# Will this change to a Trainium2 kernel pass its check?

The kernel runs 3 model parts in a row (gptneo, yuan, nllbd) on the 8 cores of one Trainium2 chip. It is written with Tile and Bass and kept as a source tree under src/, which a build step joins into one file. The check builds it, runs it in the instruction-level simulator with the race detector on, and compares the outputs with a reference. The source before the change passes.

## The change

~~~diff
--- a/src/nllbd/load.py
+++ b/src/nllbd/load.py
@@ -14,7 +14,7 @@
     out = [(k.at["mem"][:, :, :], k.ins["nllbd_mem"][:, :].rearrange("(p a) c -> p a c", a=3), None)]
     return out + [(k.at[n][:, :, :], tiles(k, n), None) for n in ("w_ck", "w_cv")]
 def loads(k):
-    out = [(k.at["w_att"][:, i, :, :], tiles(k, n), ("sc_pe", 2)) for i, n in enumerate(("w_q", "w_k", "w_v", "w_cq"))]
+    out = [(k.at["w_att"][:, i, :, :], tiles(k, n), ("got_mix", 16)) for i, n in enumerate(("w_q", "w_k", "w_v", "w_cq"))]
     for u, n, gate in ((0, "w_o", "got_y1"), (1, "w_co", "got_mix3")):
         src = k.ins[f"nllbd_{n}"][:, :].rearrange("(t p) n -> p t n", p=128)
         out += [(k.at["w_out"][:, u, t : t + 2, :], src[:, t : t + 2, :], (gate, 16)) for t in (0, 2, 4, 6)]
--- a/src/schedule.py
+++ b/src/schedule.py
@@ -20,7 +20,9 @@
     stream.batch(k, "small", load.small(k), k.act)
     stream.feed(k, 0, load.up(k) + load.down(k) + nllbd_load.memory(k))
     stream.feed(k, yuan.W_LOADS, yuan_load.projections(k), ahead=2)
-    stream.feed(k, yuan.KEY_LOADS, yuan_load.keys(k) + yuan_load.values(k))
+    keys_values = yuan_load.keys(k) + yuan_load.values(k)
+    stream.feed(k, yuan.KEY_LOADS, keys_values[:4], ahead=2)
+    stream.feed(k, yuan.KEY_LOADS + 4, keys_values[4:])
     stream.feed(k, nllbd.ATT_LOADS, nllbd_load.loads(k))
     consts.make(k)
     norm.emit(k)
@@ -65,7 +67,6 @@
     )
     merge.emit(k, 0, at["mixes3"], "got_mix3", [x])
     nllbd_norm.emit(k, 1, banks, [("merge_pe", 1), ("merge_pe", 2)])
-    merge.split(k)
     nllbd_project.cross(k)
     k.pe.wait_ge(sem["proj_act"], 3)
     vc = [at["vc"][:, j * 128 : j * 128 + 128] for j in range(3)]
@@ -73,6 +74,7 @@
         k, 1, at["qct"][:, :], at["kct"][:, :], vc, nllbd_vectors.own(k, "b_cv"), at["mixtc"][:, :], at["mixesc"][:, :, :],
         "got_mixc",
     )
+    merge.split(k)
     k.pe.wait_ge(sem["split"], 2)
     merge.emit(k, 1, at["mixesc"], "got_mixc", [at["x2hi"], at["x2lo"]])
     nllbd_norm.emit(k, 2, banks, [("merge_pe", 3), ("merge_pe", 4)])
--- a/src/yuan/load.py
+++ b/src/yuan/load.py
@@ -7,8 +7,8 @@
         out += [(k.at["w_qkv"][:, c, r : r + 4, :], src[:, r : r + 4, :], None) for r in (0, 4)]
     return out
 def keys(k):
-    past = blocks(k.ins["yuan_k_past"])
-    return [(k.at["kv"][:, n : n + 2, :], past[:, n : n + 2, :], None if n else ("got_y0t", 16)) for n in range(0, 32, 2)]
+    past, gates = blocks(k.ins["yuan_k_past"]), {0: ("up_pe", 2), 8: ("got_y0t", 16)}
+    return [(k.at["kv"][:, n : n + 2, :], past[:, n : n + 2, :], gates.get(n)) for n in range(0, 32, 2)]
 def values(k):
     past = blocks(k.ins["yuan_v_past"])
     return [(k.at["kv"][:, n : n + 2, :], past[:, n : n + 2, :], ("kt_pe", n + 2)) for n in range(0, 32, 2)]
~~~

## Review

The change alters gates of DMA loads, the batching of key loads and the place of merge.split. Which files lie in the source tree, so that the memory plan can be located?

~~~text
$ wc -l src/*
    1 src/NAME
  206 src/build.py
   73 src/common/arena.py
   11 src/common/bias.py
   30 src/common/consts.py
    6 src/common/exchange.py
   13 src/common/kit.py
   17 src/common/names.py
   19 src/common/norms.py
   11 src/common/pe.py
    3 src/common/softmax.py
   11 src/common/stream.py
    5 src/common/vectors.py
   14 src/gptneo/config.py
   27 src/gptneo/down.py
   33 src/gptneo/finish.py
   25 src/gptneo/load.py
   35 src/gptneo/norm.py
   33 src/gptneo/up.py
   13 src/main.py
   44 src/nllbd/attend.py
   18 src/nllbd/config.py
   21 src/nllbd/finish.py
   23 src/nllbd/load.py
   32 src/nllbd/memory.py
   29 src/nllbd/merge.py
   42 src/nllbd/mlp.py
   25 src/nllbd/norm.py
   33 src/nllbd/project.py
   25 src/nllbd/vectors.py
   95 src/schedule.py
   19 src/yuan/config.py
   21 src/yuan/keys.py
   20 src/yuan/load.py
   20 src/yuan/output.py
   30 src/yuan/project.py
   42 src/yuan/rotate.py
   17 src/yuan/scores.py
   38 src/yuan/soft.py
   25 src/yuan/values.py
   15 src/yuan/vectors.py
 1220 total
~~~

The listing showed 41 files, among them src/schedule.py and src/common/arena.py. In what order does src/schedule.py emit the streams and the compute parts?

~~~text
$ cat -n src/schedule.py | sed -n '1,80p'
1	from src.common import bias, consts, exchange, pe, stream
2	from src.gptneo import down, finish, load, norm, up
3	from src.nllbd import attend, memory, merge, mlp, project as nllbd_project
4	from src.nllbd import config as nllbd
5	from src.nllbd import finish as nllbd_finish
6	from src.nllbd import load as nllbd_load
7	from src.nllbd import norm as nllbd_norm
8	from src.nllbd import vectors as nllbd_vectors
9	from src.yuan import keys, output, project, rotate, scores, soft, values, vectors
10	from src.yuan import config as yuan
11	from src.yuan import load as yuan_load
12	def store(k):
13	    flat = [k.at[f"y{i}_all"][:, :, :].rearrange("p a c -> p (a c)") for i in range(3)]
14	    for f in range(4):
15	        k.act.dma_start(k.outs[0][f::4, :], flat[0][32 * f : 32 * f + 32, :])
16	    k.sp.dma_start(k.outs[2][:, :], flat[2])
17	    k.sp.dma_start(k.outs[1][:, :], flat[1])
18	def gptneo_layer(k):
19	    stream.batch(k, "rows", load.rows(k), k.act)
20	    stream.batch(k, "small", load.small(k), k.act)
21	    stream.feed(k, 0, load.up(k) + load.down(k) + nllbd_load.memory(k))
22	    stream.feed(k, yuan.W_LOADS, yuan_load.projections(k), ahead=2)
23	    stream.feed(k, yuan.KEY_LOADS, yuan_load.keys(k) + yuan_load.values(k))
24	    stream.feed(k, nllbd.ATT_LOADS, nllbd_load.loads(k))
25	    consts.make(k)
26	    norm.emit(k)
27	    stream.batch(k, "cos", yuan_load.small(k), k.pool)
28	    stream.batch(k, "small3", nllbd_load.small(k), k.pool)
29	    consts.later(k)
30	    up.emit(k)
31	    down.emit(k)
32	    vectors.emit(k)
33	    nllbd_vectors.emit(k)
34	    finish.emit(k)
35	    memory.emit(k)
36	def yuan_layer(k):
37	    project.emit(k)
38	    rotate.emit(k)
39	    bias.make(k)
40	    consts.causal(k, nllbd.NEG)
41	    stream.batch(k, "w_o", yuan_load.w_o(k), k.pool)
42	    exchange.gather(k, k.at["y0_all"][:, :, :], k.at["y0"][:, :], "got_y0")
43	    for n in range(34):
44	        if n < 32:
45	            keys.emit(k, n)
46	        if n >= 2:
47	            scores.emit(k, n - 2)
48	    soft.emit(k)
49	    values.emit(k)
50	    output.emit(k)
51	def nllbd_layer(k):
52	    at, sem = k.at, k.sem
53	    x = at["y1_all"][:, 0:4, :].rearrange("p a c -> p (a c)")
54	    banks = [k.bank[4][:, :], k.bank[5][:, :]]
55	    pe.warm(k, 0, 10, at["w_o"][:, 0:2, :].rearrange("p t n -> p (t n)"))
56	    k.pe.wait_ge(sem["got_y1"], exchange.ALL)
57	    k.pe.wait_ge(sem["causal"], 2)
58	    nllbd_norm.emit(k, 0, [x[:, 0:512], x[:, 512:1024]], [("got_y1", exchange.ALL)] * 2)
59	    nllbd_project.own(k)
60	    k.pe.wait_ge(sem["proj_act"], 2)
61	    k.pe.wait_ge(sem["proj_dve"], 1)
62	    attend.emit(
63	        k, 0, at["qkt"][:, 0:128], at["qkt"][:, 128:256], [at["v3"]], nllbd_vectors.own(k, "b_v"),
64	        at["mixt3"][:, :], at["mixes3"][:, :, :], "got_mix3",
65	    )
66	    merge.emit(k, 0, at["mixes3"], "got_mix3", [x])
67	    nllbd_norm.emit(k, 1, banks, [("merge_pe", 1), ("merge_pe", 2)])
68	    merge.split(k)
69	    nllbd_project.cross(k)
70	    k.pe.wait_ge(sem["proj_act"], 3)
71	    vc = [at["vc"][:, j * 128 : j * 128 + 128] for j in range(3)]
72	    attend.emit(
73	        k, 1, at["qct"][:, :], at["kct"][:, :], vc, nllbd_vectors.own(k, "b_cv"), at["mixtc"][:, :], at["mixesc"][:, :, :],
74	        "got_mixc",
75	    )
76	    k.pe.wait_ge(sem["split"], 2)
77	    merge.emit(k, 1, at["mixesc"], "got_mixc", [at["x2hi"], at["x2lo"]])
78	    nllbd_norm.emit(k, 2, banks, [("merge_pe", 3), ("merge_pe", 4)])
79	    merge.keep(k)
80	    nllbd_finish.own_columns(k)
~~~

The listing showed src/common/arena.py with 73 lines, which by its name likely holds the memory plan. Where are w_att, kv, x2hi, x2lo and the other tiles placed, and who shares their bytes?

~~~text
$ cat -n src/common/arena.py | sed -n '1,73p'
1	from math import prod
2	from src.common.names import BF16, F32
3	BASE, END = 16512, 229344
4	A = BASE
5	B = A + 65536
6	D = B + 65536
7	E = D + 24576
8	LANES = (
9	    (A, 65536, (("w_up", [128, 16, 1024], BF16), ("w_down", [128, 8, 2048], BF16))),
10	    (B + 40960, 24576, (
11	        ("x", [128, 2048], BF16), ("h", [128, 2048], BF16), ("ht", [128, 16, 128], BF16),
12	        ("hidt", [128, 8, 128], BF16), ("part", [128, 8, 256], BF16), ("parts", [128, 8, 256], BF16),
13	        ("b_up", [1, 1024], BF16),
14	    )),
15	    (B + 40960, 512, (("y0sq", [128, 256], BF16),)),
16	    (A, 65536, (("kv", [128, 32, 1024], BF16),)),
17	    (B, 65536, (("kt", [128, 32, 1024], BF16),)),
18	    (B, 2048, (("gb3", [6, 1024], BF16),)),
19	    (D, 24576, (("w_qkv", [128, 3, 8, 512], BF16),)),
20	    (B + 2048, 38912, (
21	        ("mem", [128, 3, 1024], BF16), ("memt", [128, 8, 384], BF16), ("w_ck", [128, 8, 128], BF16), ("w_cv", [128, 8, 128], BF16),
22	        ("gb_rows", [32, 128], BF16), ("x_own", [128, 256], BF16),
23	    )),
24	    (D, 24576, (("pick", [8, 8, 128], BF16), ("causal", [128, 128], BF16))),
25	    (B, 65536, (
26	        ("w_att", [128, 4, 8, 128], BF16), ("w_out", [128, 2, 8, 1024], BF16), ("w_up3", [128, 8, 512], BF16),
27	        ("w_down3", [128, 4, 1024], BF16),
28	    )),
29	    (A, 65536, (
30	        ("h3", [128, 1024], BF16), ("ht3", [128, 8, 128], BF16), ("stats3", [128, 2, 6], F32), ("mv3", [128, 2], F32),
31	        ("rstd3", [128, 1], F32), ("qkt", [128, 256], BF16), ("qct", [128, 128], BF16), ("v3", [128, 128], BF16),
32	        ("p3", [128, 2, 384], BF16), ("inv3", [128, 2, 128], BF16), ("pt3", [128, 2, 384], BF16), ("shift3", [128, 2], F32),
33	        ("tot3", [128, 2], F32), ("mixt3", [128, 128], BF16), ("mixtc", [128, 128], BF16), ("x2hi", [128, 1024], BF16), ("x2lo", [128, 1024], BF16),
34	        ("x3", [128, 1024], F32), ("hidt3", [128, 512], BF16), ("part3", [128, 8, 128], BF16), ("x3_own", [128, 128], F32),
35	        ("y2", [128, 128], BF16),
36	    )),
37	    (E, 8192, (*((f"turn{i}", [128, 256], F32) for i in (1, 2, 3, 4)),)),
38	    (E, 8192, (
39	        ("p0", [128, 128], F32), ("p1", [128, 128], F32), ("pn", [128, 256], BF16), ("pt", [128, 256], BF16),
40	        ("pd", [128, 8, 256], BF16),
41	    )),
42	    (E, 8192, (("y1_all", [128, 8, 256], BF16),)),
43	    (E + 8192, 16384, (("spread", [128, 8, 1024], BF16),)),
44	    (E + 8192, 16384, (
45	        ("mixes3", [128, 8, 128], BF16), ("mixesc", [128, 8, 128], BF16), ("parts3", [128, 8, 128], BF16),
46	        ("y2_all", [128, 8, 128], BF16),
47	    )),
48	    (E + 24576, END - E - 24576, (
49	        ("ident", [128, 128], BF16), ("perm", [128, 128], BF16), ("unperm", [128, 128], BF16), ("ones", [1, 128], BF16), ("mhalf", [128, 1], F32),
50	        ("gb", [128, 32], F32), ("b_down", [1, 256], BF16),
51	        ("g_next", [1, 256], BF16), ("turns", [1, 192], BF16), ("g_next32", [128, 2], F32), ("stats", [128, 4, 6], F32), ("mv", [128, 2], F32),
52	        ("rstd", [128, 1], F32), ("y0", [128, 256], BF16),
53	        ("msg0", [128, 129], F32), ("msgs0", [128, 8, 129], F32), ("y0_all", [128, 8, 256], BF16),
54	        ("w_o", [128, 16, 256], BF16), ("cos", [128, 128], F32), ("sin", [128, 64], F32),
55	        ("ms", [128, 1], F32), ("rs", [128, 1], F32), ("q16", [128, 256], BF16), ("v16", [128, 256], BF16),
56	        ("s_new", [128, 2], F32), ("p_new", [128, 2], F32), ("shift", [128, 2], F32), ("sum", [128, 2], F32), ("tot", [128, 2], F32),
57	        ("own8", [128, 8], F32), ("rsq", [128, 1], F32), ("diag0", [128, 128], BF16), ("diag1", [128, 128], BF16),
58	        ("mixt", [128, 256], BF16), ("mixes", [128, 8, 256], BF16), ("y1", [128, 256], BF16),
59	        ("gb3f", [128, 6, 8], F32), ("own3t", [128, 7], F32), ("up3t", [128, 4], F32),
60	        ("kct", [128, 384], BF16), ("vc", [128, 384], BF16), ("own3", [7, 128], BF16), ("wide3", [2, 1024], BF16), ("up3", [4, 128], BF16),
61	    )),
62	)
63	def spots():
64	    out = {}
65	    for base, room, tensors in LANES:
66	        at = base
67	        for name, shape, dtype in tensors:
68	            out[name] = (at, shape, dtype)
69	            at += -(-prod(shape[1:]) * (4 if dtype == F32 else 2) // 32) * 32
70	        assert at <= base + room, (tensors[0][0], at - base, room)
71	    return out
72	def place(nc, name, offset, shape, dtype):
73	    return nc.alloc_sbuf_tensor_at(name, shape, dtype, offset=offset)
~~~

The lane table places kv at A over w_up and w_down, and w_att at B over kt, and x2hi and x2lo in the lane at A over kv. Hazards: key loads over live w_up bytes, w_att gate got_mix, and the bank reads of merge.split moved behind cross and attend. What do split, emit and keep wait for and read?

~~~text
$ cat -n src/nllbd/merge.py | sed -n '1,29p'
1	from src.common import bias, exchange, pe
2	from src.common.names import ACT, LOAD, OP, RING
3	from src.nllbd import config
4	HALVES = slice(0, 512), slice(512, 1024)
5	def emit(k, u, mixes, arrived, x):
6	    at, sem = k.at, k.sem
7	    for n, cols in enumerate(HALVES):
8	        pairs = [bias.along_columns(k, at["wide3"], u, cols)] + [(at["ident"][:, :], part[:, cols]) for part in x]
9	        pe.chain(k, k.bank[4 + n][:, :], pairs, stop=False)
10	    pe.warm(k, 0, 8 - 2 * u, at["w_o"][:, 0:2, :].rearrange("p t n -> p (t n)"))
11	    k.pe.wait_ge(sem[arrived], exchange.ALL)
12	    for n, cols in enumerate(HALVES):
13	        for t in range(8):
14	            i = config.O_LOADS[u] + t // 2
15	            if n == 0 and t % 2 == 0:
16	                k.pe.wait_ge(sem[f"ring{i % RING}"], LOAD * (i // RING + 1))
17	            mm = pe.chain(k, k.bank[4 + n][:, :], [(mixes[:, t, :], at["w_out"][:, u, t, cols])], start=False, stop=t == 7)
18	        mm.then_inc(sem["merge_pe"], 1)
19	def split(k):
20	    at, sem = k.at, k.sem
21	    for n, cols in enumerate(HALVES):
22	        k.act.wait_ge(sem["merge_pe"], n + 1)
23	        k.act.activation(at["x2hi"][:, cols], k.bank[4 + n][:, :], ACT.Copy).then_inc(sem["split_act"], 1)
24	        k.dve.wait_ge(sem["split_act"], n + 1)
25	        k.dve.tensor_tensor(at["x2lo"][:, cols], k.bank[4 + n][:, :], at["x2hi"][:, cols], OP.subtract).then_inc(sem["split"], 1)
26	def keep(k):
27	    for n, cols in enumerate(HALVES):
28	        k.act.wait_ge(k.sem["merge_pe"], n + 3)
29	        k.act.activation(k.at["x3"][:, cols], k.bank[4 + n][:, :], ACT.Copy).then_inc(k.sem["keep"], 1)
~~~

The merge source fixes what split reads and writes. Next comes the code that split now follows. Which banks does project.cross write, and on which semaphores do its instructions wait and increment?

~~~text
$ cat -n src/nllbd/project.py | sed -n '1,33p'
1	from src.common.names import ACT, LOAD, OP, RING
2	from src.nllbd import config, norm, vectors
3	def own(k):
4	    at, sem = k.at, k.sem
5	    for i in range(config.ATT_LOADS, config.ATT_LOADS + 4):
6	        k.pe.wait_ge(sem[f"ring{i % RING}"], LOAD * (i // RING + 1))
7	    for n, t in enumerate(norm.ORDER):
8	        norm.wait_tile(k, 0, t)
9	        w, h = at["w_att"], at["ht3"][:, t, :]
10	        for c, (lhst, rhs) in enumerate(((w[:, 0, t, :], h), (w[:, 1, t, :], h), (h, w[:, 2, t, :]))):
11	            mm = k.pe.matmul(k.bank[c][:, 0:128], lhst, rhs, start=n == 0, stop=n == 7)
12	            if n == 7:
13	                mm.then_inc(sem["proj_pe"], 1)
14	    k.act.wait_ge(sem["proj_pe"], 1)
15	    k.act.activation(
16	        at["qkt"][:, 0:128], k.bank[0][:, 0:128], ACT.Identity, bias=vectors.own(k, "b_q"), scale=config.SCALE
17	    ).then_inc(sem["proj_act"], 1)
18	    k.dve.wait_ge(sem["proj_pe"], 2)
19	    k.dve.tensor_scalar(
20	        at["qkt"][:, 128:256], k.bank[1][:, 0:128], vectors.own(k, "b_k"), None, op0=OP.add
21	    ).then_inc(sem["proj_dve"], 1)
22	    k.act.wait_ge(sem["proj_pe"], 3)
23	    k.act.activation(at["v3"][:, :], k.bank[2][:, 0:128], ACT.Copy).then_inc(sem["proj_act"], 1)
24	def cross(k):
25	    at, sem = k.at, k.sem
26	    for n, t in enumerate(norm.ORDER):
27	        norm.wait_tile(k, 1, t)
28	        mm = k.pe.matmul(k.bank[0][:, 0:128], at["w_att"][:, 3, t, :], at["ht3"][:, t, :], start=n == 0, stop=n == 7)
29	    mm.then_inc(sem["proj_pe"], 1)
30	    k.act.wait_ge(sem["proj_pe"], 4)
31	    k.act.activation(
32	        at["qct"][:, :], k.bank[0][:, 0:128], ACT.Identity, bias=vectors.own(k, "b_cq"), scale=config.SCALE
33	    ).then_inc(sem["proj_act"], 1)
~~~

The second piece that split now follows is attend.emit with index 1. Which banks does it write, which engines does it use, and does any of its waits depend on split?

~~~text
$ cat -n src/nllbd/attend.py | sed -n '1,44p'
1	from src.common import exchange, pe, softmax
2	from src.common.names import ACT, OP
3	def emit(k, u, qt, kt, values, bias, mixt, mixes, arrived):
4	    at, sem, keys = k.at, k.sem, kt.shape[1]
5	    d, a, p0, d0, a0 = sem["at_dve"], sem["at_act"], 6 * u, 8 * u, 3 * u
6	    banks = (3, 0) if u == 0 else (3, 2)
7	    for h in range(2):
8	        rows, out = slice(64 * h, 64 * h + 64), k.bank[banks[h]][:, 0:keys]
9	        mm = pe.chain(k, out, [(qt[rows, :], kt[rows, :])], stop=u == 1, tile_position=(64 * h, 0))
10	        if u == 0:
11	            mm = pe.chain(k, out, [(at["ident"][:, :], at["causal"][:, :])], start=False)
12	        mm.then_inc(sem["at_pe"], 1)
13	    for h in range(2):
14	        shift, tot, scores = at["shift3"][:, h : h + 1], at["tot3"][:, h : h + 1], k.bank[banks[h]][:, 0:keys]
15	        k.dve.wait_ge(sem["at_pe"], p0 + h + 1)
16	        k.dve.reduce_max(shift, scores, axis=k.x_axis, negate=True).then_inc(d, 1)
17	        k.act.wait_ge(d, d0 + h + 1)
18	        softmax.exp(k, at["p3"][:, h, 0:keys], scores, shift, 1.0, tot, a)
19	    for h in range(2):
20	        tot = at["tot3"][:, h : h + 1]
21	        k.dve.wait_ge(a, a0 + h + 1)
22	        k.dve.reciprocal(tot, tot).then_inc(d, 1)
23	        k.dve.wait_ge(d, d0 + 2 * h + 3)
24	        k.dve.tensor_scalar(at["inv3"][:, h, :], at["ident"][:, :], tot, None, op0=OP.mult).then_inc(d, 1)
25	        k.pe.wait_ge(d, d0 + 2 * h + 4)
26	        for j in range(keys // 128):
27	            tile = k.bank[6 + h][:, j * 128 : j * 128 + 128]
28	            mm = k.pe.matmul(tile, at["p3"][:, h, j * 128 : j * 128 + 128], at["inv3"][:, h, :])
29	        mm.then_inc(sem["at_pe"], 1)
30	    k.act.wait_ge(sem["at_pe"], p0 + 3)
31	    k.act.activation(at["pt3"][:, 0, 0:keys], k.bank[6][:, 0:keys], ACT.Copy).then_inc(a, 1)
32	    k.dve.wait_ge(sem["at_pe"], p0 + 4)
33	    k.dve.tensor_copy(at["pt3"][:, 1, 0:keys], k.bank[7][:, 0:keys]).then_inc(d, 1)
34	    for h in range(2):
35	        if h == 0:
36	            k.pe.wait_ge(a, a0 + 3)
37	        else:
38	            k.pe.wait_ge(d, d0 + 7)
39	        pairs = [(v[:, 64 * h : 64 * h + 64], at["pt3"][:, h, j * 128 : j * 128 + 128]) for j, v in enumerate(values)]
40	        pe.chain(k, k.bank[1][64 * h : 64 * h + 64, 0:128], pairs, tile_position=(0, 64 * h)).then_inc(sem["at_pe"], 1)
41	    k.dve.wait_ge(sem["at_pe"], p0 + 6)
42	    k.dve.tensor_scalar(mixt, k.bank[1][:, 0:128], bias, None, op0=OP.add).then_inc(d, 1)
43	    k.pool.wait_ge(d, d0 + 8)
44	    exchange.gather(k, mixes, mixt, arrived)
~~~

The early key loads are gated by up_pe at 2 instead of got_y0t at 16. Where does gptneo up read w_up, and after which matmuls is up_pe incremented?

~~~text
$ cat -n src/gptneo/up.py | sed -n '1,33p'
1	from src.common.names import ACT, LOAD, RING
2	from src.gptneo import config
3	from src.gptneo.load import SMALL
4	def emit(k):
5	    at, sem = k.at, k.sem
6	    for t in range(16):
7	        i = config.UP_LOADS + t // 2
8	        k.pe.wait_ge(sem[f"ring{i % RING}"], LOAD * (i // RING + 1))
9	        if t // 4 % 2 == 0:
10	            k.pe.wait_ge(sem["n1_act"], t // 8 * 4 + t % 4 + 1)
11	        else:
12	            k.pe.wait_ge(sem["n1_dve"], 12 + t // 8 * 4 + t % 4 + 1)
13	        for j in range(8):
14	            k.pe.matmul(
15	                k.bank[4 + j // 4][:, j % 4 * 128 : j % 4 * 128 + 128],
16	                at["w_up"][:, t, j * 128 : j * 128 + 128], at["ht"][:, t, :],
17	                start=t == 0 and j % 4 == 0, stop=False, skip_group_check=True,
18	            )
19	    k.pe.wait_ge(sem["small"], 16 * SMALL)
20	    for j in range(8):
21	        mm = k.pe.matmul(
22	            k.bank[4 + j // 4][:, j % 4 * 128 : j % 4 * 128 + 128],
23	            at["b_up"][:, j * 128 : j * 128 + 128], at["ones"][:, :],
24	            start=False, stop=j % 4 == 3, skip_group_check=True,
25	        )
26	        if j % 4 == 3:
27	            mm.then_inc(sem["up_pe"], 1)
28	    for half in range(2):
29	        k.act.wait_ge(sem["up_pe"], half + 1)
30	        k.act.activation(
31	            at["hidt"][:, 4 * half : 4 * half + 4, :], k.bank[4 + half][:, :].rearrange("p (j n) -> p j n", j=4),
32	            ACT.Gelu_apprx_tanh,
33	        ).then_inc(sem["up_act"], 1)
~~~

up.emit lines 20 to 27 show up_pe incremented on the bias matmuls behind the w_up matmuls at lines 13 to 18. The got_mix gate at 16 is open: a remote arrival might meet it. Which semaphore does exchange.gather name, and how large is exchange.ALL?

~~~text
$ cat -n src/common/exchange.py | sed -n '1,6p'
1	ALL = 16
2	SENT = 16
3	def gather(k, out, src, sem):
4	    k.pool.remote_dma_broadcast_einops(out, src, k.sem[sem], k.sem["sent"], repeat="R p c -> S p R c")
5	def scatter(k, out, src, sem):
6	    k.pool.remote_dma_broadcast_einops(out, src, k.sem[sem], k.sem["sent"], rearrange="R p S c -> S p R c")
~~~

Next come the readers of kt, whose bytes w_att overlaps. Which engines read kt in scores and which instruction increments sc_pe?

~~~text
$ cat -n src/yuan/scores.py | sed -n '1,17p'
1	from src.yuan import rotate
2	def emit(k, n):
3	    at, sem = k.at, k.sem
4	    if n == 0:
5	        k.pe.wait_ge(sem["rot_dve"], rotate.SPREAD)
6	        k.pe.wait_ge(sem["qkv_act"], 1)
7	    k.pe.wait_ge(sem["kt_dve" if n % 2 else "kt_act"], n // 2 + 1)
8	    for h in range(2):
9	        for f in range(4):
10	            c = 2 * f + h
11	            mm = k.pe.matmul(
12	                k.bank[h][32 * f : 32 * f + 32, 0:128],
13	                at["spread"][:, 4 * h + f, n * 32 : n * 32 + 32], at["kt"][:, n, c * 128 : c * 128 + 128],
14	                start=n == 0, stop=n == 31, tile_position=(0, 32 * f),
15	            )
16	        if n == 31:
17	            mm.then_inc(sem["sc_pe"], 1)
~~~

scores.emit lines 8 to 17 show PE matmuls as kt readers, with sc_pe raised at block 31; exchange.gather names a semaphore, and line 1 of exchange.py sets ALL to 16. The got_mix gate against kt is open. The values stage reads kv and likely sends the mixes. How does it order its work before the gather that raises got_mix, and which loads does it wait for?

~~~text
$ cat -n src/yuan/values.py | sed -n '1,25p'
1	from src.common.names import ACT, LOAD, RING
2	from src.yuan import config, soft
3	def emit(k):
4	    at, sem = k.at, k.sem
5	    mix = k.bank[2][:, 0:256].rearrange("p (h g f) -> p g f h", h=2, f=4)
6	    k.pe.wait_ge(sem["soft_dve"], soft.EXPANDED)
7	    for g in range(32):
8	        i = config.VALUE_LOADS + g // 2
9	        k.pe.wait_ge(sem[f"ring{i % RING}"], LOAD * (i // RING + 1))
10	        for r in range(8):
11	            weights = at["pd"][:, :, r * 32 + g].rearrange("p (f h) -> p f h", h=2)
12	            k.pe.matmul(
13	                mix[:, g, :, :], at["kv"][:, g, r * 128 : r * 128 + 128], weights,
14	                start=g == 0 and r == 0, stop=False, skip_group_check=True,
15	            )
16	    k.pe.wait_ge(sem["qkv_act"], 1)
17	    k.pe.wait_ge(sem["soft_dve"], soft.DIAGONAL)
18	    for h in range(2):
19	        mm = k.pe.matmul(
20	            k.bank[2][:, h * 128 : h * 128 + 128], at["v16"][:, h * 128 : h * 128 + 128], at[f"diag{h}"][:, :],
21	            start=False, stop=h == 1, skip_group_check=True,
22	        )
23	    mm.then_inc(sem["pv_pe"], 1)
24	    k.act.wait_ge(sem["pv_pe"], 1)
25	    k.act.activation(at["mixt"][:, :], k.bank[2][:, 0:256], ACT.Copy).then_inc(sem["mix_act"], 1)
~~~

The got_mix gate remains open. Which line sends the mixes, with which semaphore and after which wait?

~~~text
$ cat -n src/yuan/output.py | sed -n '1,20p'
1	from src.common import exchange
2	from src.common.names import ACT
3	def emit(k):
4	    at, sem = k.at, k.sem
5	    k.pool.wait_ge(sem["mix_act"], 1)
6	    exchange.gather(k, at["mixes"][:, :, :], at["mixt"][:, :], "got_mix")
7	    k.pe.wait_ge(sem["w_o"], 16 * 4)
8	    k.pe.wait_ge(sem["qkv_act"], 1)
9	    acc = k.bank[3][:, 0:256]
10	    k.pe.matmul(acc, at["unperm"][:, :], at["y0"][:, :], start=True, stop=False)
11	    k.pe.wait_ge(sem["got_mix"], exchange.ALL)
12	    for t in range(16):
13	        mm = k.pe.matmul(
14	            acc, at["mixes"][:, t // 2, t % 2 * 128 : t % 2 * 128 + 128], at["w_o"][:, t, :], start=False, stop=t == 15
15	        )
16	    mm.then_inc(sem["o_pe"], 1)
17	    k.act.wait_ge(sem["o_pe"], 1)
18	    k.act.activation(at["y1"][:, :], acc, ACT.Copy).then_inc(sem["o_act"], 1)
19	    k.pool.wait_ge(sem["o_act"], 1)
20	    exchange.gather(k, at["y1_all"][:, :, :], at["y1"][:, :], "got_y1")
~~~

output.emit line 6 sends mixt under got_mix after mix_act, behind pv_pe. The old w_att gate was sc_pe at 2. Does soft wait for sc_pe at 2 before soft_dve reaches the counts that values waits for?

~~~text
$ cat -n src/yuan/soft.py | sed -n '1,38p'
1	from src.common import softmax
2	from src.common.names import ACT, OP
3	from src.yuan import rotate
4	EXPANDED, DIAGONAL = 17, 19
5	def emit(k):
6	    at, sem, d, a = k.at, k.sem, k.sem["soft_dve"], k.sem["soft_act"]
7	    col = lambda name, h: at[name][:, h : h + 1]
8	    scores = [k.bank[h][:, 0:128] for h in range(2)]
9	    k.dve.wait_ge(sem["rot_dve"], rotate.SCORE)
10	    for h in range(2):
11	        k.dve.wait_ge(sem["sc_pe"], h + 1)
12	        k.dve.reduce_max(col("shift", h), scores[h], axis=k.x_axis).then_inc(d, 1)
13	    for h in range(2):
14	        k.dve.wait_ge(d, h + 1)
15	        k.dve.tensor_scalar(col("shift", h), col("shift", h), col("s_new", h), -1.0, op0=OP.max, op1=OP.mult).then_inc(d, 1)
16	    for h in range(2):
17	        k.act.wait_ge(d, h + 3)
18	        softmax.exp(k, at[f"p{h}"][:, :], scores[h], col("shift", h), 1.0, col("sum", h), a)
19	        k.act.activation(col("p_new", h), col("s_new", h), ACT.Exp, bias=col("shift", h)).then_inc(a, 1)
20	    k.dve.wait_ge(a, 4)
21	    k.dve.tensor_tensor(at["tot"][:, :], at["sum"][:, :], at["p_new"][:, :], OP.add).then_inc(d, 1)
22	    k.dve.wait_ge(d, 5)
23	    k.dve.reciprocal(at["tot"][:, :], at["tot"][:, :]).then_inc(d, 1)
24	    k.dve.wait_ge(d, 6)
25	    for h in range(2):
26	        out = at["pn"][:, :].rearrange("p (r h s) -> p h r s", r=8, h=2)[:, h, :, :]
27	        k.dve.tensor_scalar(
28	            out, at[f"p{h}"][:, :].rearrange("p (r s) -> p r s", r=8), col("tot", h), None, op0=OP.mult
29	        ).then_inc(d, 1)
30	    k.dve.wait_ge(d, 8)
31	    k.dve.transpose(at["pt"][:, :], at["pn"][:, :]).then_inc(d, 1)
32	    k.dve.wait_ge(d, 9)
33	    for c in range(8):
34	        k.dve.tensor_scalar(at["pd"][:, c, :], at["pt"][:, :], at["own8"][:, c : c + 1], None, op0=OP.mult).then_inc(d, 1)
35	    for h in range(2):
36	        k.dve.tensor_scalar(
37	            at[f"diag{h}"][:, :], at["unperm"][:, :], col("p_new", h), col("tot", h), op0=OP.mult, op1=OP.mult
38	        ).then_inc(d, 1)
~~~

soft.py line 11 waits on DVE for sc_pe at 1 before soft_dve can rise to 1 and for sc_pe at 2 before it can rise past 1, and values.py line 6 waits for soft_dve at 17, so the sender's own scores precede its mixes. The remaining question for the run: do the race detector and the comparison accept the changed gates and the later split?

## Verdict

1. Key blocks 0 to 7 now load after up_pe 2, not got_y0t. They cover 8 * 2048 bytes of A, inside w_up (16 * 2048). up.py lines 13 to 27 put the w_up matmuls before up_pe. Block 8 is now gated by got_y0t.
2. The load queue cannot block: up_pe needs loads queued earlier; got_mix needs value loads queued earlier.
3. w_att covers kt blocks 0 to 3. sc_pe, soft.py line 11, values.py line 6, mix_act and output.py line 6 precede the own share of got_mix. That 16 includes the own share is likely, as output.py lines 11 to 16 read all slots after it.
4. The moved split reads banks 4 and 5; cross and attend use 0, 1, 2, 3, 6, 7. schedule line 76 still holds the PE before merge rewrites 4 and 5. Neither cross nor attend waits for split, so no cycle.
5. The weightiest risk is step 3; the exact detector rule stayed unread. Likely it passes.

Forecast: passes.

## The check

~~~text
tile_stack_gptneo_yuan_nllbd.py: 39 modules, 1056 lines
Relative error of output 0 in the simulator: 2.730e-03
Relative error of output 1 in the simulator: 3.980e-03
Relative error of output 2 in the simulator: 6.561e-03
1 passed
~~~

## What the pass rests on

The changed kernel passed with relative errors of 2.730e-03, 3.980e-03 and 6.561e-03, so the changed gates and the later split were accepted. The lines read name up_pe at 2 as the gate of key blocks 0 to 7 over w_up. Does the check fail when that gate alone is removed?

The SP wait for up_pe at 2 in src/yuan/load.py orders the DMA writes of kv blocks 0 to 7 behind the PE matmuls that read w_up in src/gptneo/up.py lines 13 to 18, since both tiles start at A. Without it, the ring waits order the key loads behind the w_up loads but not behind the PE reads. The race detector should report a kv write against a w_up read. The gate of block 8 stays.

~~~diff
--- a/src/yuan/load.py
+++ b/src/yuan/load.py
@@ -7,7 +7,7 @@
         out += [(k.at["w_qkv"][:, c, r : r + 4, :], src[:, r : r + 4, :], None) for r in (0, 4)]
     return out
 def keys(k):
-    past, gates = blocks(k.ins["yuan_k_past"]), {0: ("up_pe", 2), 8: ("got_y0t", 16)}
+    past, gates = blocks(k.ins["yuan_k_past"]), {8: ("got_y0t", 16)}
     return [(k.at["kv"][:, n : n + 2, :], past[:, n : n + 2, :], gates.get(n)) for n in range(0, 32, 2)]
 def values(k):
     past = blocks(k.ins["yuan_v_past"])
~~~

Data race: the race detector should raise RaceCondition for a kv key load on the SP queue against a PE matmul that reads w_up in src/gptneo/up.py, with no semaphore ordering the two.

~~~text
tile_stack_gptneo_yuan_nllbd.py: 39 modules, 1056 lines
E   concourse.bass_interp.WorkerRaceCondition: Worker process crashed during simulation: 1 (exit code 1), 2 (exit code 1), 3 (exit code 1), 4 (exit code 1), 5 (exit code 1), 6 (exit code 1), 7 (exit code 1), 8 (exit code 1)
E   Worker 1 raised bass_rust.RaceCondition: Single-core race (core 0)
E   WRITE(timed_kernel/kv_104) without proper synchronization with prior op READ(timed_kernel/w_up_94) which is PE instruction #18, but this WRITE is only synchronized with PE instructions through #0. The current op is SDMA packets on HWDGE queue of SP (qSPDynamicHW) engines 0,1,2,3,4,5,6,7,8,9,10,11,12,13,14,15 (#26 on engine 0).
E   Prior Instruction I-481 :  PE Matmult wait:S[n1_act]>=1 out=[dt.float32@bank4_set:[[512, 128], [1, 128]]] in=[dt.bfloat16@timed_kernel/ht_98_set:[[2048, 128], [1, 128]], dt.bfloat16@timed_kernel/w_up_94_set:[[16384, 128], [1, 128]]] start_tensor_calc=True stop_tensor_calc=False tile_size=(128, 128) tile_position=(0, 0)  layer=timed_kernel
E   Current Instruction I-260 :  SP DMACopy wait:S[ring0]>=64 out=[dt.bfloat16@timed_kernel/kv_104_set:[[32768, 128], [1024, 2], [1, 1024]]] in=[dt.bfloat16@yuan_k_past_set:[[1024, 128], [131072, 2], [1, 1024]]] queue=qSPDynamicHW mode=Copy oob_is_err=True cce_op=AluOpType.bypass single_packet=False ant_dge_precooked=True  update:S[ring2]+=16 layer=timed_kernel
E   Prior READ AP: PhysicalAccessPattern(ap=[[16384, 128], [1, 128]], offset=0, dtype=dt.bfloat16, dynamic_ap_info=None, memref='timed_kernel/w_up_94', memsetref='timed_kernel/w_up_94_set', shape_register=None, bass_ap=None)
E   Current WRITE AP: PhysicalAccessPattern(ap=[[32768, 128], [1024, 2], [1, 1024]], offset=0, dtype=dt.bfloat16, dynamic_ap_info=None, memref='timed_kernel/kv_104', memsetref='timed_kernel/kv_104_set', shape_register=None, bass_ap=None)
E   Shadow view of prior READ:98
E   Shadow view of current WRITE:9
E   Prior Instruction Traceback:
E     File "test_sim_stack_gptneo_yuan_nllbd.py", line 1161, in test_tile_stack_gptneo_yuan_nllbd
E       _rtest()
E     File "test_sim_stack_gptneo_yuan_nllbd.py", line 867, in test_tile_stack_gptneo_yuan_nllbd
E       _ret = tile_stack_gptneo_yuan_nllbd_kernel(tc, ins, outs)
E     File "src/main.py:13, in tile_stack_gptneo_yuan_nllbd_kernel
E       schedule__run(k)
E     File "src/schedule.py:88, in schedule__run
E       schedule__gptneo_layer(k)
E     File "src/schedule.py:32, in schedule__gptneo_layer
E       gptneo_up__emit(k)
E     File "src/gptneo/up.py:14, in gptneo_up__emit
E       k.pe.matmul(
E   Current Instruction Traceback:
E     File "test_sim_stack_gptneo_yuan_nllbd.py", line 1161, in test_tile_stack_gptneo_yuan_nllbd
E       _rtest()
E     File "test_sim_stack_gptneo_yuan_nllbd.py", line 867, in test_tile_stack_gptneo_yuan_nllbd
E       _ret = tile_stack_gptneo_yuan_nllbd_kernel(tc, ins, outs)
E     File "src/main.py:13, in tile_stack_gptneo_yuan_nllbd_kernel
E       schedule__run(k)
E     File "src/schedule.py:88, in schedule__run
E       schedule__gptneo_layer(k)
E     File "src/schedule.py:24, in schedule__gptneo_layer
E       common_stream__feed(k, yuan_config__KEY_LOADS, keys_values[:4], ahead=2)
E     File "src/common/stream.py:8, in common_stream__feed
E       k.sp.dma_start(dst, src).then_inc(k.sem[f"ring{i % common_names__RING}"], common_names__LOAD)
E   caused by RuntimeError: in instruction I-260: OpDebugInfo(OpDebugInfoData { op_name: None, tensorizer_id: None, filename: Some("tile_stack_gptneo_yuan_nllbd.py"), lineno: Some(179), bass_funcname: Some("common_stream__feed"), kernel_name: Some("test_tile_stack_gptneo_yuan_nllbd:timed_kernel"), 
E   (The other workers' errors are in this exception's `raised`, and on stderr.)
1 failed
~~~

## Why

In src/yuan/load.py the changed kernel gates the first key load on up_pe at 2, and the next three follow on the same SP queue. These four loads write kv blocks 0 to 7 over w_up, as both tiles start at A in src/common/arena.py. In src/gptneo/up.py the PE increments up_pe on bias matmuls issued after those reading w_up. With that gate the check passed; without it, all 8 workers crashed, worker 1 with RaceCondition: the write of the first key load against a w_up read by the PE. The runs do not isolate the got_mix gate of w_att, the ahead=2 ring waits or the moved merge.split.

The first key loads over w_up held behind got_y0t before the change and behind up_pe at 2 after it, and a race was reported on the first when neither wait stood ahead of it.

Read before the verdict: src/schedule.py:1-80, src/common/arena.py:1-73, src/nllbd/merge.py:1-29, src/nllbd/project.py:1-33, src/nllbd/attend.py:1-44, src/gptneo/up.py:1-33, src/common/exchange.py:1-6, src/yuan/scores.py:1-17, src/yuan/values.py:1-25, src/yuan/output.py:1-20, src/yuan/soft.py:1-38.
